# Will this change to a Trainium2 kernel pass its check?

The kernel runs 3 model parts in a row (switch, bloom560, glmedge) on the 8 cores of one Trainium2 chip. It is written with Tile and Bass and kept as a source tree under src/, which a build step joins into one file. The check builds it, runs it in the instruction-level simulator with the race detector on, and compares the outputs with a reference. The source before the change passes.

## The change

~~~diff
--- a/src/bloom560/sections.py
+++ b/src/bloom560/sections.py
@@ -32,11 +32,11 @@
         biases = prepare.biases(k)
         warm(k, 3, 14)
         rest(k, "z2t")
-        load.load_up(k, (6,))
+        load.load_up(k, (5, 6))
         k.dve.wait(k.nc.sync, biases)
         load.load_up(k, (2, 7))
         load.load_row_biases(k)
-        load.load_down(k, range(4))
+        load.load_down(k, range(3))
         attention.attention(k, biases)
 def feed(k):
     nc = k.nc
@@ -49,7 +49,7 @@
         gain = glm_load.load_gain(k)
         touch(k, pe="wo2 wu2_0 wu2_3 wu2_6 wu2_2 wu2_7 wd2_0 wd2_1", act="hid2", dve="z3 h3t")
         rest(k, "mix2")
-        late = load.load_down(k, range(4, 8))
+        late = load.load_down(k, range(3, 8))
         outproj.begin(k)
         warm(k, 2, 4)
         ticks = outproj.project(k)
@@ -60,8 +60,6 @@
         finished(k, k.dve, "own3")
         gelu = mlp.up(k, ready)
         finished(k, k.pe, *(f"wu2_{i}" for i in range(8)))
-        k.pe.wait(nc.sync, k.pe.n)
-        glm_load.load_down(k)
         nc.scalar.preload_act_table_set(LN_EXP)
         fold = glm_mlp.Fold(k, loaded)
         fold.multiply("gate")
--- a/src/common/stream.py
+++ b/src/common/stream.py
@@ -20,5 +20,5 @@
     for sem, count in tickets:
         engine.wait_ge(sem, count)
 def rest(k, name):
-    k.stream.load(getattr(k.a, name), k.a.first_column(name)[0:1, :], k.ins["bloom560_b_o"][0:1].unsqueeze(0))
+    return k.stream.load(getattr(k.a, name), k.a.first_column(name)[1:2, :], k.ins["bloom560_b_o"][0:1].unsqueeze(0))
 
--- a/src/glmedge/load.py
+++ b/src/glmedge/load.py
@@ -8,7 +8,6 @@
         got[name] = [st.load(tile, tile[:, h, :, :], w[h, :, :, :]) for h in range(2)]
     return got
 def load_down(k):
-    w = k.ins["glmedge_w_down"][:, :].rearrange("(k p) f -> p k f", p=128)
-    for i in range(0, 6, 2):
-        k.stream.load(k.a.wd3, k.a.wd3[:, i : i + 2, :], w[:, i : i + 2, :])
+    w = k.ins["glmedge_w_down"][:, :].rearrange("(k p) (h f) -> h p k f", p=128, h=2)
+    return [k.stream.load(k.a.wd3, k.a.wd3[:, :, 1024 * h : 1024 * h + 1024], w[h, :, :, :]) for h in range(2)]
 
--- a/src/glmedge/mlp.py
+++ b/src/glmedge/mlp.py
@@ -60,9 +60,13 @@
     a = k.a
     for n in range(4):
         k.nc.tensor.matmul(a.bank(BANKS[n]), a.own3[0:32, :], a.y1b[0:32, 512 * (n % 2) : 512 * (n % 2) + 512], start=True, stop=False)
-def down(k, hid):
+def down(k, hid, got, rested):
     nc, a, pe = k.nc, k.a, k.pe
+    landed(nc.vector, rested)
+    landed(nc.scalar, rested)
     for n in range(4):
+        if n % 2 == 0:
+            landed(nc.tensor, got[n // 2])
         for m in range(FT):
             k.dve.wait(nc.tensor, hid[m // 4])
             last = nc.tensor.matmul(a.bank(BANKS[n]), a.hid3[:, m, :], a.wd3[:, m, 512 * n : 512 * n + 512], start=False, stop=m == FT - 1)
--- a/src/glmedge/sections.py
+++ b/src/glmedge/sections.py
@@ -1,7 +1,7 @@
 from src.common.order import finished, section
 from src.common.stream import rest
 from src.common.warm import touch, warm
-from src.glmedge import mlp
+from src.glmedge import load, mlp
 def feed(k):
     with section(
         k, "glm_mlp",
@@ -10,13 +10,15 @@
         dve="ps gate3 hid3 part3_1",
     ):
         k.nc.scalar.preload_act_table_set("silu_and_others")
-        touched = touch(k, pe="w3g own3 y1b", act="x4 gate3", dve="part3_0", spare=4)
+        touched = touch(k, pe="w3g own3 y1b", act="x4 gate3", dve="hid3", spare=4)
+        rested = rest(k, "z4")
+        got = load.load_down(k)
         mlp.residual(k)
         warm(k, 3, 5)
         turned = mlp.turn(k)
         k.pe.wait(k.nc.sync, k.pe.n)
         warm(k, 3, 3)
-        mlp.down(k, mlp.gate_up(k, turned, touched))
+        mlp.down(k, mlp.gate_up(k, turned, touched), got, rested)
 def finish(k):
     with section(k, "glm_sum", pe="ps same16 parts3_0 parts3_1 zeros", act="ps zeros y2_1", dve="ps y2_1"):
         touch(k, pe="same16", dve="y2_0", spare=4)
--- a/src/schedule.py
+++ b/src/schedule.py
@@ -25,10 +25,11 @@
         exchange(k, [(a.got2[:], a.mix2[:])], rearrange=HEADS)
         y0.send()
         bloom.feed(k)
+        on_rank0(k, y0.store)
         exchange(k, [(a.x4n[:], a.z4[1:32:2, :])], repeat="R j f -> S (R j) f")
         y1.send()
         glm.feed(k)
-        on_rank0(k, lambda: (y0.store(), y1.own()))
+        on_rank0(k, y1.own)
         exchange(k, [(a.parts3_0[:], a.part3_0[:]), (a.parts3_1[:], a.part3_1[:])], rearrange="R (S j) f -> S (R j) f", sizes=dict(j=16))
         glm.finish(k)
         y2.own()
--- a/src/switch/sections.py
+++ b/src/switch/sections.py
@@ -129,7 +129,7 @@
         rest(k, "sent")
         got_down = load.load_expert(k, "down")
         bloom_load.load_out_projection(k)
-        bloom_load.load_up(k, (3, 4, 5))
+        bloom_load.load_up(k, (3, 4))
         ready = experts.compaction(k)
         aside = prepare.alongside(k)
         hid = experts.gate_up(k, ready, aside)
~~~

## Review

The change moves loads of wd3, wu2_5 and wd2_3, and makes rest return a ticket. Which files of src/ define streams, memory placement and sections?

~~~text
$ wc -l src/*
    1 src/NAME
   57 src/bloom560/attention.py
    4 src/bloom560/config.py
   30 src/bloom560/front.py
   36 src/bloom560/load.py
   35 src/bloom560/mlp.py
   51 src/bloom560/outproj.py
   23 src/bloom560/plan.py
   59 src/bloom560/prepare.py
   42 src/bloom560/qkv.py
   76 src/bloom560/sections.py
  206 src/build.py
   40 src/common/arena.py
   16 src/common/columns.py
   56 src/common/constants.py
   55 src/common/exchange.py
   28 src/common/kernel.py
   16 src/common/norm.py
   32 src/common/order.py
  142 src/common/softmax.py
   23 src/common/stream.py
   16 src/common/warm.py
    3 src/glmedge/config.py
   35 src/glmedge/front.py
   13 src/glmedge/load.py
   84 src/glmedge/mlp.py
   16 src/glmedge/plan.py
   28 src/glmedge/sections.py
   29 src/main.py
   37 src/schedule.py
   59 src/switch/attention.py
    9 src/switch/combine.py
    6 src/switch/config.py
   77 src/switch/experts.py
   47 src/switch/fallback.py
   53 src/switch/front.py
   22 src/switch/load.py
   40 src/switch/outproj.py
   45 src/switch/plan.py
   53 src/switch/qkv.py
   70 src/switch/route.py
  138 src/switch/sections.py
 1908 total
~~~

The listing shows src/common/stream.py, arena.py, order.py and three plan.py files. How does stream.py turn a load into a queue entry and a semaphore ticket, and what does rest write?

~~~text
$ cat -n src/common/stream.py | sed -n '1,23p'
1	RING = 16
2	class Stream:
3	    def __init__(self, tc):
4	        self.queue = tc.nc.sync
5	        self.ring = [tc.alloc_semaphore(f"load{i}") for i in range(RING)]
6	        self.next, self.counts, self.done = 0, [0] * RING, {}
7	    def reset(self):
8	        self.counts, self.done = [0] * RING, {}
9	    def load(self, tensor, out, in_):
10	        i = self.next
11	        self.next = (i + 1) % RING
12	        sem = self.ring[i]
13	        if self.counts[i]:
14	            self.queue.wait_ge(sem, self.counts[i])
15	        self.queue.dma_start(out=out, in_=in_).then_inc(sem, 16)
16	        self.counts[i] += 16
17	        self.done.setdefault((sem, self.counts[i]), []).append(tensor[:])
18	        return sem, self.counts[i]
19	def landed(engine, *tickets):
20	    for sem, count in tickets:
21	        engine.wait_ge(sem, count)
22	def rest(k, name):
23	    k.stream.load(getattr(k.a, name), k.a.first_column(name)[0:1, :], k.ins["bloom560_b_o"][0:1].unsqueeze(0))
~~~

stream.py lines 1 to 18 show a sixteen-semaphore ring; load waits on the sync queue before it reuses a semaphore whose count since the last reset is not zero. How does order.py open and close a section?

~~~text
$ cat -n src/common/order.py | sed -n '1,32p'
1	from contextlib import contextmanager
2	class Counter:
3	    def __init__(self, tc, name, engine):
4	        self.sem, self.engine, self.n = tc.alloc_semaphore(name), engine, 0
5	        self.seen = {}
6	    def __call__(self, ins, by=1):
7	        ins.then_inc(self.sem, by)
8	        self.n += by
9	        return self.n
10	    def wait(self, engine, tick):
11	        if tick > self.seen.get(engine, 0):
12	            engine.wait_ge(self.sem, tick)
13	            self.seen[engine] = tick
14	    def reset(self):
15	        self.n, self.seen = 0, {}
16	def finished(k, counter, *names):
17	    k.early.setdefault((counter.sem, counter.n), []).extend(getattr(k.a, x)[:] for x in names)
18	@contextmanager
19	def section(k, name, **uses):
20	    counters = dict(pe=k.pe, act=k.act, dve=k.dve, pool=k.pool)
21	    for c in counters.values():
22	        c.reset()
23	    k.stream.reset()
24	    k.early, done = {}, {}
25	    with k.tc.tile_critical(name=name, done=done):
26	        yield
27	        for which, names in uses.items():
28	            c = counters[which]
29	            assert c.n, (name, which)
30	            done.setdefault((c.sem, c.n), []).extend(getattr(k.a, x)[:] for x in names.split())
31	        for key, tensors in (*k.early.items(), *k.stream.done.items()):
32	            done.setdefault(key, []).extend(tensors)
~~~

At which offsets does the third layer place wd3, z4, hid3 and part3_0?

~~~text
$ cat -n src/glmedge/plan.py | sed -n '1,16p'
1	from src.common.arena import A0, BF, F32, WO2, WU2, stack
2	PLAN = {
3	    **stack(WO2, ("w3g", [2, 8, 768], BF), ("w3u", [2, 8, 768], BF), end=A0 + 22_016),
4	    **stack(WU2, ("wd3", [6, 2048], BF)),
5	    **stack(A0 + 22_016, ("part3_0", [1024], BF), ("part3_1", [1024], BF), ("parts3_0", [1024], BF), ("parts3_1", [1024], BF)),
6	    **stack(A0 + 22_016, ("z4", [1024], BF)),
7	    **stack(WU2 + 24_576, ("y2all_0", [1024], BF), ("y2all_1", [1024], BF), ("y2_0", [1024], BF), ("y2_1", [1024], BF)),
8	    **stack(A0 + 30_208, ("hid3", [6, 128], BF), ("gate3", [768], F32), ("x4", [8, 128], BF), ("junk3", [512], BF), end=A0 + 38_400),
9	    **stack(A0 + 45_088, ("x4n", [1024], BF)),
10	    **stack(
11	        A0 + 38_400,
12	        ("own3", [128], BF), ("r3", [2], F32), ("g3", [2, 8], BF), ("g3f", [2, 8], F32),
13	        end=A0 + 38_944,
14	    ),
15	    **stack(A0 + 48_160, ("strip3", [240], BF)),
16	}
~~~

At which offsets does the second layer place its tiles, among them the wu2 and wd2 slices?

~~~text
$ cat -n src/bloom560/plan.py | sed -n '1,23p'
1	from src.common.arena import A0, BF, F32, W0, WD2, WO2, WQ2, WU2, stack
2	PLAN = {
3	    **{f"wd2_{c}": (WD2 + 8192 * c, [4, 1024], BF) for c in range(8)},
4	    **{f"wu2_{c}": (WU2 + 8192 * c, [4096], BF) for c in range(8)},
5	    **stack(WO2, ("wo2", [8, 1024], BF)),
6	    **stack(WQ2, ("wraw2", [3, 6, 128], BF), ("wqkv2", [6, 3, 128], BF), end=A0),
7	    **stack(WU2 + 16_384, ("wext2", [3, 6, 128], BF), end=WU2 + 21_504),
8	    **stack(W0 + 40_960, ("s2", [2, 1024], F32), ("p2", [2, 1024], BF), ("pt2", [2, 1024], BF), end=W0 + 57_344),
9	    **stack(W0 + 57_344, ("alibi2", [2, 1024], F32), end=WU2),
10	    **stack(
11	        A0,
12	        ("y0b", [768], BF), ("z2", [768], BF), ("z2t", [2, 6, 64], BF), ("qa2", [1024], BF), ("qb2", [1024], BF), ("k2", [1024], BF),
13	        ("vt2", [1024], BF), ("v2", [8, 2, 65], BF), ("nat2", [4, 64], BF), end=A0 + 22_016,
14	    ),
15	    **stack(A0 + 22_016, ("zall2_0", [8, 6, 64], BF), ("zall2_1", [8, 6, 64], BF), ("mix2", [8, 128], BF), ("got2", [8, 128], BF)),
16	    **stack(A0 + 22_016, ("hid2", [32, 128], BF), ("h3t", [8, 128], BF), ("z3", [1024], BF)),
17	    **stack(A0 + 38_944, ("y1b", [1024], BF), ("brow2", [2, 1024], BF), end=A0 + 45_088),
18	    **stack(
19	        A0 + 47_136,
20	        ("slope2", [2], BF), ("ga2", [6], BF), ("ba2", [6], BF), ("gx2", [6], BF), ("bx2", [6], BF), ("ga2f", [6], F32), ("gx2f", [6], F32),
21	        ("gm2", [8], BF), ("bm2", [8], BF), ("gm2f", [8], F32), ("bm2f", [8], F32), ("negm2", [16], F32), ("rec2", [8], F32), ("bias2", [4], F32), ("st2", [4, 6], F32), ("mv2", [2], F32), ("shift2", [1], F32), end=A0 + 48_160,
22	    ),
23	}
~~~

The plans show wd3 over wu2_0 to wu2_2 and z4 at the address of part3_0. Which bytes do store, send and the exchange read, and on which engines?

~~~text
$ cat -n src/common/exchange.py | sed -n '1,55p'
1	from concourse import mybir
2	from concourse.replica_groups import get_cc_xor_peer_info
3	from src.common.arena import BF
4	from src.common.kernel import CORES
5	def exchange(k, parts, **pattern):
6	    sent = k.nc.gpsimd.remote_dma_broadcast_local_sem_inc * len(parts)
7	    with k.tc.collective(replica_groups=CORES, shared_outs=[out for out, _ in parts], sems=len(parts) + 1) as cc:
8	        for (out, in_), sem in zip(parts, cc.sems):
9	            inc = cc.remote_dma_broadcast_einops(out, in_, remote_sem=sem, local_sem=cc.sems[-1], **pattern)
10	            cc.wait_inc(sem, inc, acquire=[out])
11	        cc.wait_inc(cc.sems[-1], sent, acquire_for_writing=[in_ for _, in_ in parts], block_collective=True)
12	def on_rank0(k, work):
13	    for arm in k.tc.SwitchCoreId([mybir.EngineType.SP], n=128):
14	        if arm.logical % 8 == 0:
15	            work()
16	def to_rank0(k, moves):
17	    tc = k.tc
18	    with tc.collective(replica_groups=CORES, shared_outs=[every for _, every, _ in moves], sems=len(moves), stream=moves[0][0].tensor.name) as cc:
19	        for arm in tc.SwitchCoreId([mybir.EngineType.Pool], n=128):
20	            rank = arm.logical % 8
21	            if rank:
22	                peer = get_cc_xor_peer_info(arm.logical, rank, node_id_4=arm.node_id_4)
23	                route = dict(pid=peer.peer_pid, routing_id=peer.peer_routing_id, dma_engine_mask=peer.peer_dma_mask)
24	                for (part, _, place), sem in zip(moves, cc.sems):
25	                    cc.remote_dma(place(rank), part, remote_sem=sem, **route)
26	                continue
27	            cc.wait_entry_barrier(synchronizes=[])
28	            masks = [get_cc_xor_peer_info(arm.logical ^ r, r, node_id_4=arm.node_id_4).peer_dma_mask for r in range(1, 8)]
29	            for (_, every, _), sem in zip(moves, cc.sems):
30	                cc.wait_inc(sem, sum(mask.bit_count() for mask in masks), acquire=[every])
31	class Rows:
32	    def __init__(self, k, tile, out):
33	        self.k, self.tile = k, tile
34	        self.every = k.nc.dram_tensor(f"{tile.name}_all", [8, 128, tile.shape[1]], BF)
35	        self.rows = out[:, :].rearrange("(b r j) f -> b r j f", b=4, r=8)
36	    def own(self):
37	        self.k.nc.sync.dma_start(out=self.rows[:, 0, :, :], in_=self.tile[:])
38	    def send(self):
39	        to_rank0(self.k, [(self.tile[:], self.every[:, :, :], lambda rank: self.every[rank, :, :])])
40	    def store(self):
41	        pieces = lambda rows: rows.rearrange("r j f -> r (j f)").rearrange("r (c e) -> c r e", e=2048)
42	        for b in range(4):
43	            self.k.nc.sync.dma_start(out=pieces(self.rows[b, 1:, :, :]), in_=pieces(self.every[1:, 32 * b : 32 * b + 32, :]))
44	class Blocks:
45	    def __init__(self, k, tiles, out):
46	        self.k, self.tiles, self.out = k, tiles, out
47	    def own(self):
48	        for tile, _, cols in self.tiles:
49	            self.k.nc.scalar.dma_start(out=self.out[0:16, cols], in_=tile[0:16, :])
50	    def send(self):
51	        place = lambda every: lambda rank: every[16 * rank : 16 * rank + 16, :]
52	        to_rank0(self.k, [(tile[0:16, :], every[:, :], place(every)) for tile, every, _ in self.tiles])
53	    def store(self):
54	        for _, every, cols in self.tiles:
55	            self.k.nc.sync.dma_start(out=self.out[16:, cols], in_=every[16:, :])
~~~

Among the hazards are wd3 over wu2_0 to wu2_2, part3_0 written before z4 is sent, and y0 stored earlier. Which engines in mlp.py touch part3_0?

~~~text
$ cat -n src/glmedge/mlp.py | sed -n '1,80p'
1	from src.common.arena import BF
2	from src.common.kernel import ACTF, ALU
3	from src.common.order import finished
4	from src.common.stream import landed
5	from src.glmedge.config import FT, KT
6	BANKS = (0, 1, 2, 7)
7	class Fold:
8	    def __init__(self, k, loaded):
9	        self.k, self.loaded, self.ticks = k, loaded, {}
10	        landed(k.nc.vector, *loaded["g"])
11	        self.gain = k.dve(k.nc.vector.tensor_copy(k.a.g3f[:], k.a.g3[:]))
12	    def multiply(self, name):
13	        k, s = self.k, self.k.nc.scalar
14	        k.dve.wait(s, self.gain)
15	        landed(s, self.loaded[name][0])
16	        w = k.a.w3g if name == "gate" else k.a.w3u
17	        self.ticks[name] = [k.act(s.activation(w[:, 0, t, :], w[:, 0, t, :], ACTF.Copy, scale=k.a.g3f[:, 0, t : t + 1])) for t in range(KT)]
18	    def add(self, name, tiles):
19	        k, v = self.k, self.k.nc.vector
20	        if 0 in tiles:
21	            landed(v, self.loaded[name][1])
22	        w = k.a.w3g if name == "gate" else k.a.w3u
23	        for t in tiles:
24	            k.act.wait(v, self.ticks[name][t])
25	            last = v.scalar_tensor_tensor(w[:, 0, t, :], w[:, 1, t, :], k.a.g3f[:, 1, t : t + 1], w[:, 0, t, :], op0=ALU.mult, op1=ALU.add)
26	        k.dve(last)
27	def turn(k):
28	    nc, a, act = k.nc, k.a, k.act
29	    ticks = []
30	    for half, bank in enumerate((5, 6)):
31	        out = a.bank(bank, dtype=BF)[:, 0:512]
32	        for t in range(4):
33	            last = nc.tensor.transpose(out[:, 128 * t : 128 * t + 128], a.x4n[:, 4 * half + t :: KT], a.ident[:])
34	        k.pe.wait(nc.scalar, k.pe(last))
35	        ticks.append(act(nc.scalar.copy(a.x4[:, 4 * half : 4 * half + 4, :], out.rearrange("p (k r) -> p k r", k=4))))
36	    return ticks
37	def gate_up(k, turned, touched):
38	    nc, a, pe, v, s, dve, act = k.nc, k.a, k.pe, k.nc.vector, k.nc.scalar, k.dve, k.act
39	    hid = a.hid3[:].rearrange("p m t -> p (m t)")
40	    ticks = []
41	    for i, w in enumerate((a.w3g, a.w3u)):
42	        for first, n in ((0, 4), (4, 2)):
43	            if first:
44	                k.dve.wait(nc.tensor, touched)
45	            for m in range(first, first + n):
46	                out = a.bank(3 + 2 * i + first // 4)[:, 128 * (m % 4) : 128 * (m % 4) + 128]
47	                for t in range(KT):
48	                    act.wait(nc.tensor, turned[i or t // 4])
49	                    last = nc.tensor.matmul(out, w[:, 0, t, 128 * m : 128 * m + 128], a.x4[:, t, :], start=t == 0, stop=t == KT - 1)
50	            tick = pe(last)
51	            pe.wait(v if i else s, tick)
52	            lo, hi = 128 * first, 128 * (first + n)
53	            if i == 0:
54	                gate = act(s.activation(a.gate3[:, lo:hi], a.bank(3 + first // 4)[:, 0 : hi - lo], ACTF.Silu))
55	            else:
56	                act.wait(v, gate)
57	                ticks.append(dve(v.tensor_tensor(hid[:, lo:hi], a.gate3[:, lo:hi], a.bank(5 + first // 4)[:, 0 : hi - lo], op=ALU.mult)))
58	    return ticks
59	def residual(k):
60	    a = k.a
61	    for n in range(4):
62	        k.nc.tensor.matmul(a.bank(BANKS[n]), a.own3[0:32, :], a.y1b[0:32, 512 * (n % 2) : 512 * (n % 2) + 512], start=True, stop=False)
63	def down(k, hid):
64	    nc, a, pe = k.nc, k.a, k.pe
65	    for n in range(4):
66	        for m in range(FT):
67	            k.dve.wait(nc.tensor, hid[m // 4])
68	            last = nc.tensor.matmul(a.bank(BANKS[n]), a.hid3[:, m, :], a.wd3[:, m, 512 * n : 512 * n + 512], start=False, stop=m == FT - 1)
69	        eng, c, copy = (nc.scalar, k.act, nc.scalar.copy) if n % 2 else (nc.vector, k.dve, nc.vector.tensor_copy)
70	        pe.wait(eng, pe(last))
71	        c(copy((a.part3_1 if n // 2 else a.part3_0)[:, 512 * (n % 2) : 512 * (n % 2) + 512], a.bank(BANKS[n])))
72	        if n == 1:
73	            finished(k, k.act, "part3_0")
74	            finished(k, k.dve, "part3_0")
75	def add_up(k, half):
76	    nc, a, pe = k.nc, k.a, k.pe
77	    parts, y2 = ((a.parts3_0, a.y2_0), (a.parts3_1, a.y2_1))[half]
78	    for n in range(2):
79	        cols, out = slice(512 * n, 512 * n + 512), a.bank(BANKS[2 * half + n])[0:16, :]
80	        tick = pe(nc.tensor.matmul(out, a.same16[:], parts[:, cols], start=True, stop=True))
~~~

mlp.down writes part3_0 on the vector and scalar engines at lines 69 to 71, and Counter.reset clears only Python counts. Where do the docs define tile_critical?

~~~text
$ grep -rnE tile_critical docs
(library or docs, not printed)
~~~

The third layer's sections were seen only as a diff. Which engines name wd3, hid3, z4, part3_0 and part3_1 in the glm_mlp section?

~~~text
$ cat -n src/glmedge/sections.py | sed -n '1,28p'
1	from src.common.order import finished, section
2	from src.common.stream import rest
3	from src.common.warm import touch, warm
4	from src.glmedge import mlp
5	def feed(k):
6	    with section(
7	        k, "glm_mlp",
8	        pe="ps w3g w3u x4n x4 own3 y1b hid3 wd3 zeros ident",
9	        act="ps zeros gate3 part3_1 x4",
10	        dve="ps gate3 hid3 part3_1",
11	    ):
12	        k.nc.scalar.preload_act_table_set("silu_and_others")
13	        touched = touch(k, pe="w3g own3 y1b", act="x4 gate3", dve="part3_0", spare=4)
14	        mlp.residual(k)
15	        warm(k, 3, 5)
16	        turned = mlp.turn(k)
17	        k.pe.wait(k.nc.sync, k.pe.n)
18	        warm(k, 3, 3)
19	        mlp.down(k, mlp.gate_up(k, turned, touched))
20	def finish(k):
21	    with section(k, "glm_sum", pe="ps same16 parts3_0 parts3_1 zeros", act="ps zeros y2_1", dve="ps y2_1"):
22	        touch(k, pe="same16", dve="y2_0", spare=4)
23	        warm(k, 3, 2)
24	        mlp.add_up(k, 0)
25	        finished(k, k.act, "y2_0")
26	        finished(k, k.dve, "y2_0")
27	        mlp.add_up(k, 1)
28	        rest(k, "part3_1")
~~~

The grep of docs pointed to 02-tile.md lines 118 to 140 for critical sections. At which instruction does Tile place the waits of a section with done?

~~~text
$ cat -n docs/trainium-docs/programming-models/02-tile.md | sed -n '76,155p'
(library or docs, not printed)
~~~

02-tile.md says that with done= Tile holds a body instruction behind earlier work on its tensors, that tensors placed by alloc_sbuf_tensor_at with different names over common bytes are ordered at the section's edges, and that Tile adds no wait between the instructions of a body. On which engine does the wait on the sends of z4 run, for which rest now waits?

~~~text
$ grep -rnE 'acquire_for_writing|block_collective' lib/concourse
(library or docs, not printed)
~~~

The library grep pointed to tile.py lines 733 to 806. What do the data-only and the executed waits do for writers of z4 and for the earlier y0 store?

~~~text
$ cat -n lib/concourse/tile.py | sed -n '730,806p'
(library or docs, not printed)
~~~

tile.py lines 739 to 752 say that reads and writes of an acquire buffer made later on this core are held until the arrivals, that for an acquire_for_writing buffer the later writes are held, and that block_collective=True makes the wait execute on Pool. Does the changed kernel pass the check?

## Verdict

1. The change moves loads of wu2_5, wd2_3 and wd3, moves rest to row 1, drops part3_0 from touch and stores y0 earlier.
2. z4 and part3_0 share A0+22016. Now rest writes z4[1], a row the exchange sends; the executed wait (exchange.py line 11) precedes that write, and vector and scalar wait for its ticket before their copies.
3. wd3 covers wu2_0 to wu2_2. The dropped PE wait is replaced by the edge: wu2 tiles stay listed at their PE count, and the wd3 load in the next section waits for it. PE waits for half n // 2, whose columns match matmul n.
4. The y0 store waits for arrivals whose sends precede bloom.feed, so no cycle is seen; how Tile places the arm's waits was read only in the documentation.
5. The largest risk, part3_0 against the send of z4, is ordered.

Forecast: passes.

## The check

~~~text
tile_stack_switch_bloom560_glmedge.py: 40 modules, 1747 lines
Relative error of output 0 in the simulator: 4.140e-03
Relative error of output 1 in the simulator: 6.874e-03
Relative error of output 2 in the simulator: 7.983e-03
1 passed
~~~

## What the pass rests on

The check passed, with relative errors of 4.140e-03, 6.874e-03 and 7.983e-03. The choice falls on the vector engine's wait for the ticket of rest in mlp.down. Without that wait, does the race detector find the write of rest into z4 unordered with the copy into part3_0?

The line landed(nc.vector, rested) in src/glmedge/mlp.py makes the vector engine wait until the DMA of rest has written z4[1:2], first column. z4 and part3_0 both lie at A0+22016, and both accesses are in the body of glm_mlp, where Tile adds no wait between them. The vector copy for n = 0 writes the same cell of part3_0. PE waits for wd3 loads issued later on the sync queue, but their semaphores likely do not prove that the earlier DMA completed. Without the line the two writes should be a data race.

~~~diff
--- a/src/glmedge/mlp.py
+++ b/src/glmedge/mlp.py
@@ -62,7 +62,6 @@
         k.nc.tensor.matmul(a.bank(BANKS[n]), a.own3[0:32, :], a.y1b[0:32, 512 * (n % 2) : 512 * (n % 2) + 512], start=True, stop=False)
 def down(k, hid, got, rested):
     nc, a, pe = k.nc, k.a, k.pe
-    landed(nc.vector, rested)
     landed(nc.scalar, rested)
     for n in range(4):
         if n % 2 == 0:
~~~

Data race: the race detector likely raises RaceCondition between the DMA write of z4 row 1 by rest on the sync queue and the vector engine's copy into part3_0 in section glm_mlp.

~~~text
tile_stack_switch_bloom560_glmedge.py: 40 modules, 1746 lines
Relative error of output 0 in the simulator: 4.140e-03
Relative error of output 1 in the simulator: 6.874e-03
Relative error of output 2 in the simulator: 7.983e-03
1 passed
~~~

The patched kernel passed, so the vector wait alone was not needed for a pass; those lines did not show why. The other candidate is the PE wait for wd3. Do the docs say how an early read is reported: by written bytes or by RaceCondition?

~~~text
$ grep -rnE 'potentially conflicting|RaceCondition|same queue.*(order|FIFO)|race detector.*(DMA|queue)' docs
(library or docs, not printed)
~~~

Which library file raises RaceCondition or prints the potentially conflicting text?

~~~text
$ grep -rnE 'potentially conflicting|RaceCondition' lib/concourse
(library or docs, not printed)
~~~

The library grep pointed to race_detector.pyi line 141, which names RaceCondition. Can a wait for a later DMA of the same queue prove an earlier one complete there, and how is an unawaited DMA write reported?

~~~text
$ cat -n lib/concourse/race_detector.pyi | sed -n '100,179p'
(library or docs, not printed)
~~~

race_detector.pyi lines 133 to 139 describe how a DMA's completion can, with proves_earlier_writes, also prove writes registered at or below the listed position of each listed ring, which likely explains the pass; they did not show how an unawaited write is reported. The next guard is the PE wait for wd2_3, moved into feed. Does dropping that wait alone fail?

In src/bloom560/mlp.py PE waits for each late ticket at the first matmul of its slice. The change adds slice 3 to late, because wd2_3 now loads in the body of bloom_mlp, where Tile adds no wait between the instructions. The earlier PE waits that were read are for previous sections, scalar gelu ticks and norm ticks, and the scalar engine waits for the later gate load after its gelus. The ticket of slice 4 comes after slice 3 is read. Without the wait for slice 3, its DMA write and matmul read should be unordered.

~~~diff
--- a/src/bloom560/mlp.py
+++ b/src/bloom560/mlp.py
@@ -27,7 +27,7 @@
         row_bias(k, 1, lo)
         for m in range(FT):
             k.act.wait(nc.tensor, ticks[m // 4])
-            if lo == 0 and m % 4 == 0 and m // 4 in late:
+            if lo == 0 and m % 4 == 0 and m // 4 in late and m != 12:
                 nc.tensor.wait_ge(*late[m // 4])
             w = getattr(a, f"wd2_{m // 4}")
             last = nc.tensor.matmul(a.ps[:, lo:hi], a.hid2[:, m, :], w[:, m % 4, lo:hi], start=False, stop=m == FT - 1, skip_group_check=True)
~~~

Data race: the race detector likely raises RaceCondition for the PE matmul reading wd2_3 at m = 12 in bloom_mlp against the sync queue's load of wd2_3; the bytes have likely landed by then.

~~~text
tile_stack_switch_bloom560_glmedge.py: 40 modules, 1747 lines
E   concourse.bass_interp.WorkerRaceCondition: Worker process crashed during simulation: 1 (exit code 1), 2 (exit code 1), 3 (exit code 1), 4 (exit code 1), 5 (exit code 1), 6 (exit code 1), 7 (exit code 1), 8 (exit code 1)
E   Worker 1 raised bass_rust.RaceCondition: Single-core race (core 0)
E   READ(timed_kernel/wd2_3_179) without proper synchronization with prior op WRITE(timed_kernel/wd2_3_179) that updates load9 to 80, but this READ only waited on load9 >= 64. The prior op is SDMA packets on HWDGE queue of SP (qSPDynamicHW) engines 0,1,2,3,4,5,6,7,8,9,10,11,12,13,14,15 (#74 on engine 0).
E   Prior Instruction I-2729 :  SP DMACopy wait:S[load9]>=64 out=[dt.bfloat16@timed_kernel/wd2_3_179_set:[[4096, 128], [1024, 4], [1, 1024]]] in=[dt.bfloat16@bloom560_w_down_set+1572864:[[1024, 128], [131072, 4], [1, 1024]]] queue=qSPDynamicHW mode=Copy oob_is_err=True cce_op=AluOpType.bypass single_packet=False ant_dge_precooked=True  update:S[load9]+=16 layer=timed_kernel
E   Current Instruction I-3169 :  PE Matmult out=[dt.float32@ps_set:[[4096, 128], [1, 512]]] in=[dt.bfloat16@timed_kernel/wd2_3_179_set:[[4096, 128], [1, 512]], dt.bfloat16@timed_kernel/hid2_213_set+1536:[[4096, 128], [1, 128]]] start_tensor_calc=False stop_tensor_calc=False tile_size=(128, 128) tile_position=(0, 0)  layer=timed_kernel
E   Prior WRITE AP: PhysicalAccessPattern(ap=[[4096, 128], [1024, 4], [1, 1024]], offset=0, dtype=dt.bfloat16, dynamic_ap_info=None, memref='timed_kernel/wd2_3_179', memsetref='timed_kernel/wd2_3_179_set', shape_register=None, bass_ap=None)
E   Current READ AP: PhysicalAccessPattern(ap=[[4096, 128], [1, 512]], offset=0, dtype=dt.bfloat16, dynamic_ap_info=None, memref='timed_kernel/wd2_3_179', memsetref='timed_kernel/wd2_3_179_set', shape_register=None, bass_ap=None)
E   Shadow view of prior WRITE:1313
E   Shadow view of current READ:1688
E   Prior Instruction Traceback:
E     File "test_sim_stack_switch_bloom560_glmedge.py", line 1161, in test_tile_stack_switch_bloom560_glmedge
E       _rtest()
E     File "test_sim_stack_switch_bloom560_glmedge.py", line 867, in test_tile_stack_switch_bloom560_glmedge
E       _ret = tile_stack_switch_bloom560_glmedge_kernel(tc, ins, outs)
E     File "src/main.py:29, in tile_stack_switch_bloom560_glmedge_kernel
E       schedule__run(k)
E     File "src/schedule.py:27, in schedule__run
E       bloom560_sections__feed(k)
E     File "src/bloom560/sections.py:52, in bloom560_sections__feed
E       late = bloom560_load__load_down(k, range(3, 8))
E     File "src/bloom560/load.py:33, in bloom560_load__load_down
E       return {c: k.stream.load(tile, tile[:], w[c, :, :, :]) for c, tile in tiles.items()}
E     File "src/common/stream.py:15, in load
E       self.queue.dma_start(out=out, in_=in_).then_inc(sem, 16)
E   Current Instruction Traceback:
E     File "test_sim_stack_switch_bloom560_glmedge.py", line 1161, in test_tile_stack_switch_bloom560_glmedge
E       _rtest()
E     File "test_sim_stack_switch_bloom560_glmedge.py", line 867, in test_tile_stack_switch_bloom560_glmedge
E       _ret = tile_stack_switch_bloom560_glmedge_kernel(tc, ins, outs)
E     File "src/main.py:29, in tile_stack_switch_bloom560_glmedge_kernel
E       schedule__run(k)
E     File "src/schedule.py:27, in schedule__run
E       bloom560_sections__feed(k)
E     File "src/bloom560/sections.py:70, in bloom560_sections__feed
E       done = bloom560_mlp__down(k, gelu, late)
E     File "src/bloom560/mlp.py:33, in bloom560_mlp__down
E       last = nc.tensor.matmul(a.ps[:, lo:hi], a.hid2[:, m, :], w[:, m % 4, lo:hi], start=False, stop=m == bloom560_config__FT - 1, skip_group_check=True)
E   caused by RuntimeError: in instruction I-3169: OpDebugInfo(OpDebugInfoData { op_name: None, tensorizer_id: None, filename: Some("tile_stack_switch_bloom560_glmedge.py"), lineno: Some(735), bass_funcname: Some("bloom560_mlp__down"), kernel_name: Some("test_tile_stack_switch_bloom560_glmedge:timed_kernel"), 
E   (The other workers' errors are in this exception's `raised`, and on stderr.)
1 failed
~~~

## Why

The change loads wd2_3 in the body of bloom_mlp and puts its ticket into late, so down in src/bloom560/mlp.py makes PE wait before the matmul at m = 12. Without that wait the run raised RaceCondition: the matmul had only waited for load9 >= 64, while the sync queue's load updates load9 to 80. The runs do not isolate what orders z4, wd3 and wu2_5.

The first try slipped in guessing that PE's waits for later wd3 loads would not cover rest. The kernel passed without the vector wait; the copy for n = 0 still follows PE's wait for got[0], but no run isolates that chain.

In these runs, with load and matmul of wd2_3 in one body, the matmul raced without PE's wait for the ticket; kernels that kept PE's wait for every late slice passed.

Read before the verdict: src/common/stream.py:1-23, src/common/order.py:1-32, src/glmedge/plan.py:1-16, src/bloom560/plan.py:1-23, src/common/exchange.py:1-55, src/glmedge/mlp.py:1-80, src/glmedge/sections.py:1-28, docs/trainium-docs/programming-models/02-tile.md:76-155, lib/concourse/tile.py:730-806.
